# Will this change to a Trainium2 kernel pass its check?

The kernel runs 3 model parts in a row (wan, longf, mobilellm) on the 8 cores of one Trainium2 chip. It is written with Tile and Bass and kept as a source tree under src/, which a build step joins into one file. The check builds it, runs it in the instruction-level simulator with the race detector on, and compares the outputs with a reference. The source before the change passes.

## The change

~~~diff
--- a/src/mobilellm/layer.py
+++ b/src/mobilellm/layer.py
@@ -14,6 +14,8 @@
     ctx.m_kv_in = [ctx.arena.next("m_kv_in") for _ in range(3)]
     for t in ctx.m_kv_in:
         ctx.nc.gpsimd.memset(t[:], 0.0)
+def clear_shares(ctx):
+    ctx.nc.gpsimd.memset(ctx.arena["m_both"][:], 0.0)
 def send_third(ctx, c):
     y, hold = ctx.arena["m_y"], ctx.arena.next("m_hold")
     ctx.m_holds.append(hold)
@@ -22,11 +24,20 @@
         half, at = slice(192 * s, 192 * s + 192), WIDTH * c + 192 * s
         return [Send(0, hold[:, g, half], y[:, at:at + 192], 8)]
     ctx.m_rows_sent.append(ctx.net.post(f"y2{c}", table, [hold], [y]))
+def send_share(ctx, share):
+    both = ctx.arena["m_both"]
+    def table(r):
+        g, s = divmod(r, 2)
+        return [Send(0, both[:, s, g, :], share[:], 8)]
+    ctx.m_share_sent = ctx.net.post("y2share", table, [both], [share])
 def store_rows(ctx):
-    out = ctx.outs[2].rearrange("(g p) d -> p g d", p=128)
+    nc, both, out = ctx.nc, ctx.arena["m_both"], ctx.outs[2].rearrange("(g p) d -> p g d", p=128)
+    ctx.net.land(ctx.m_share_sent, nc.vector)
+    nc.vector.tensor_add(both[:, 0], both[:, 0], both[:, 1])
     for c, (t, hold) in enumerate(zip(ctx.m_rows_sent, ctx.m_holds)):
         ctx.net.land(t, ctx.nc.sync)
         store(ctx, out[:, :, WIDTH * c:WIDTH * c + WIDTH], hold[:])
+    store(ctx, out[:, :, 2 * WIDTH:], both[:, 0])
 def run(ctx, h, rows_sent, stores):
     a, net, nc = ctx.arena, ctx.net, ctx.nc
     ctx.m_rows_sent, ctx.m_holds = [], []
@@ -40,5 +51,5 @@
     play((out, 4))
     stores()
     drain(out, sublayer.norm(ctx, a["m_x1"]))
-    drain(sublayer.hidden(ctx, ctx.m_h2), sublayer.down(ctx, a["m_x1"], lambda c: send_third(ctx, c)))
+    drain(sublayer.hidden(ctx, ctx.m_h2), sublayer.down(ctx, a["m_x1"], lambda c: send_third(ctx, c), lambda share: send_share(ctx, share)))
 
--- a/src/mobilellm/plan.py
+++ b/src/mobilellm/plan.py
@@ -24,7 +24,8 @@
         Buf("m_x1", (128, D), F32, "m_o", "m_out"), Buf("m_n", (128, D), BF16, "m_o", "m_norm"),
         Buf("m_ss", (128, 5), F32, start, "m_out"),
         Buf("m_gate", (128, 4, T), BF16, "m_ff", "m_ff", copies=2), Buf("m_hid", (128, FF_TILES, T), BF16, "m_ff", "m_down"),
-        Buf("m_y", (128, D), BF16, "m_down", "m_out"), Buf("m_hold", (128, 4, 384), BF16, "m_qkv", "m_out", copies=3),
+        Buf("m_y", (128, D), BF16, "m_down", "m_out"), Buf("m_hold", (128, 4, 384), BF16, "m_qkv", "m_out", copies=2), Buf("m_both", (128, 2, 4, 384), BF16, "w_out", "m_out"),
+        Buf("m_share", (128, 384), BF16, "m_down", "m_out"),
     ]
 def loads(ins):
     w = {n: ins["mobilellm_w_" + n] for n in ("q", "k", "v", "o", "gate", "up", "down")}
--- a/src/mobilellm/sublayer.py
+++ b/src/mobilellm/sublayer.py
@@ -66,7 +66,7 @@
             finish(*late)
         late = (c, *both)
         yield
-def down(ctx, x1, done):
+def down(ctx, x1, done, last):
     nc, a = ctx.nc, ctx.arena
     hid, y = a["m_hid"], a["m_y"]
     def product(c):
@@ -82,5 +82,17 @@
         cols = slice(WIDTH * c, WIDTH * c + WIDTH)
         nc.vector.tensor_add(y[:, cols], x1[:, cols], got[:, 0, :])
         done(c)
-    yield from share_and_add(ctx, "m_down", "m_part", "m_in_d", 3, product, finish, add, lag=1)
+    def end(ps):
+        share = a["m_share"]
+        nc.vector.scalar_tensor_tensor(share[:], x1[:, 2 * WIDTH:], 0.5, ps, op0=ALU.mult, op1=ALU.add)
+        last(share)
+    both = share_and_add(ctx, "m_down", "m_part", "m_in_d", 2, product, finish, add, lag=1)
+    for _ in range(2):
+        next(both)
+        yield
+    ps = product(2)
+    next(both)
+    yield
+    end(ps)
+    yield from both
 
--- a/src/schedule.py
+++ b/src/schedule.py
@@ -34,6 +34,7 @@
         handed = []
         rest = wan.run(ctx, lambda c: (longf_qkv.halo_buffers(c), mobilellm.clear_first(c)), lambda: (longf_start.fetches(ctx), mobilellm_start.fetches(ctx)),
                 chain(longf.prepare(ctx), mobilellm.prepare(ctx)), lambda: handed.append(longf_handover.send(ctx)))
+        mobilellm.clear_shares(ctx)
         longf.run(ctx, handed[0], chain(rest, wan_output.rows(ctx)), lambda: handed.append(mobilellm_handover.send_columns(ctx)))
         longf_output.rows(ctx)
         rows = mobilellm_handover.send_rows(ctx)
--- a/src/wan/cross.py
+++ b/src/wan/cross.py
@@ -42,10 +42,10 @@
         for j in range(2):
             nc.tensor.matmul(ps[u][:, j, :], cq[:, 2 * u + j, :], ck[:, 2 * u + j, :], start=True, stop=True)
     yield
+    query_scale(ctx, f"cq{t}", ctx.sums[t], stat, stat_in, rc)
+    yield
     for u in range(3):
         nc.vector.tensor_reduce(st[u][:, 0:2], ps[u][:], axis=AXIS.X, op=ALU.max, negate=True)
-    yield
-    query_scale(ctx, f"cq{t}", ctx.sums[t], stat, stat_in, rc)
     yield
     def weights(u):
         p[u] = a.next("p")
@@ -59,7 +59,7 @@
             part = p[u][:, 256 * j:256 * j + 256]
             nc.vector.tensor_scalar(part, part, st[u][:, 6 + j:7 + j], None, op0=ALU.mult)
         pT[u] = a.next("pT")
-        flip(ctx, TR, p[u][:, 0:512], [(128 * b, 128) for b in range(4)], pT[u][:, 0:4, :], nc.vector.tensor_copy)
+        flip(ctx, TR, p[u][:, 0:512], [(128 * b, 128) for b in range(4)], pT[u][:, 0:4, :], nc.scalar.copy if u == 1 else nc.vector.tensor_copy)
     def sums(u):
         g = u // 2
         if u != 1:
~~~

## Review

Which files make up src/, and so where are the arena, the network posts and the schedule that the change touches likely to lie?

~~~text
$ wc -l src/*
     1 src/NAME
   206 src/build.py
    69 src/common/arena.py
    41 src/common/consts.py
    15 src/common/context.py
   100 src/common/exchange.py
     5 src/common/fetch.py
     6 src/common/matmul.py
    36 src/common/norms.py
    31 src/common/order.py
    11 src/common/pipeline.py
     7 src/common/rank0.py
    20 src/common/residual.py
    28 src/common/softmax.py
    51 src/common/stream.py
     9 src/common/tables.py
     9 src/common/transpose.py
     6 src/common/types.py
    28 src/common/vectors.py
    39 src/longf/attention.py
    17 src/longf/config.py
    21 src/longf/handover.py
    38 src/longf/layer.py
    17 src/longf/output.py
    36 src/longf/plan.py
    44 src/longf/qkv.py
    24 src/longf/start.py
    57 src/longf/sublayer.py
    11 src/main.py
    38 src/mobilellm/attention.py
    16 src/mobilellm/config.py
    44 src/mobilellm/handover.py
    43 src/mobilellm/layer.py
    44 src/mobilellm/plan.py
    60 src/mobilellm/qkv.py
    24 src/mobilellm/start.py
    85 src/mobilellm/sublayer.py
    49 src/schedule.py
    35 src/wan/attention.py
    22 src/wan/config.py
    74 src/wan/cross.py
    75 src/wan/ffn.py
   124 src/wan/layer.py
    24 src/wan/ln1.py
    53 src/wan/mod.py
    19 src/wan/output.py
    82 src/wan/plan.py
    67 src/wan/proj.py
    25 src/wan/reduce.py
    52 src/wan/source.py
    48 src/wan/start.py
  2086 total
~~~

The listing showed the files of src/, among them src/common/arena.py with 69 lines and src/common/exchange.py with 100. How does the arena place buffers?

~~~text
$ cat -n src/common/arena.py | sed -n '1,69p'
1	from dataclasses import dataclass
2	from concourse import bass, mybir
3	BANK = 2048
4	LIMIT = 212_800
5	@dataclass(frozen=True)
6	class Buf:
7	    name: str
8	    shape: tuple
9	    dtype: object
10	    first: str
11	    last: str
12	    copies: int = 1
13	    @property
14	    def slot_bytes(self):
15	        n = 1
16	        for d in self.shape[1:]:
17	            n *= d
18	        return -(-n * mybir.dt.size(self.dtype) // 32) * 32
19	    @property
20	    def bytes(self):
21	        return self.slot_bytes * self.copies
22	def place(bufs, stages):
23	    at = {s: i for i, s in enumerate(stages)}
24	    span = {b.name: (at[b.first], at[b.last]) for b in bufs}
25	    long = lambda b: 1 + span[b.name][1] - span[b.name][0]
26	    for key in (lambda b: -b.bytes * long(b), lambda b: -b.bytes * long(b) ** 2, lambda b: -b.bytes * long(b) ** 0.5,
27	                lambda b: (-long(b), -b.bytes), lambda b: -b.bytes, lambda b: (span[b.name][0], -b.bytes)):
28	        placed, lost = _lowest(sorted(bufs, key=key), span)
29	        if not lost:
30	            return placed
31	    raise AssertionError(f"SBUF plan: no room for {lost}")
32	def _lowest(bufs, span):
33	    placed = {}
34	    for b in bufs:
35	        lo, hi = span[b.name]
36	        assert lo <= hi, b.name
37	        taken = sorted((placed[o.name], placed[o.name] + o.bytes) for o in bufs
38	                       if o.name in placed and span[o.name][0] <= hi and lo <= span[o.name][1])
39	        off = 0
40	        for a, z in taken:
41	            if off + b.bytes <= a:
42	                break
43	            off = max(off, z)
44	        if off + b.bytes > LIMIT:
45	            return placed, b.name
46	        placed[b.name] = off
47	    return placed, None
48	class Arena:
49	    def __init__(self, pool, bufs, stages):
50	        self.pool, self.bufs = pool, {b.name: b for b in bufs}
51	        assert len(self.bufs) == len(bufs), "two buffers of one name"
52	        self.offsets, self.made, self.turn = place(bufs, stages), {}, {}
53	    def __getitem__(self, name):
54	        if name not in self.made:
55	            self.made[name] = self.next(name)
56	        return self.made[name]
57	    def next(self, name):
58	        b = self.bufs[name]
59	        turn = self.turn[name] = self.turn.get(name, -1) + 1
60	        off = self.offsets[name] + b.slot_bytes * (turn % b.copies)
61	        return self.pool.tile(list(b.shape), b.dtype, name=f"{name}_{turn}", offset=off)
62	class Banks:
63	    def __init__(self, pool):
64	        self.pool, self.turn, self.count = pool, {}, 0
65	    def take(self, ring, shape, dtype):
66	        turn = self.turn[ring] = self.turn.get(ring, -1) + 1
67	        self.count += 1
68	        bank = ring[turn % len(ring)]
69	        return self.pool.tile(list(shape), dtype, name=f"ps{self.count}", offset=bank * BANK)
~~~

How do post and land count semaphores?

~~~text
$ cat -n src/common/exchange.py | sed -n '1,80p'
1	from dataclasses import dataclass, field
2	from concourse.replica_groups import get_cc_xor_peer_info
3	N_ARMS = 128
4	RANKS = 8
5	GROUPS = (2, 4, 6)
6	@dataclass
7	class Send:
8	    to: int
9	    out: object
10	    src: object
11	    engines: int = 16
12	    def count(self, rank):
13	        return min(self.engines, 16 if (self.to ^ rank) < 4 else 8)
14	@dataclass
15	class Line:
16	    recv: object
17	    sent: object
18	    arrived: int = 0
19	    left: int = 0
20	@dataclass
21	class Transfer:
22	    line: Line
23	    arrive: int
24	    leave: int
25	    dsts: list
26	    srcs: list
27	def _mask(full, n):
28	    bits = [b for b in range(16) if full >> b & 1][:n]
29	    return sum(1 << b for b in bits)
30	class Net:
31	    def __init__(self, tc):
32	        self.tc, self.nc, self.open, self.shared = tc, tc.nc, {}, {}
33	        self.lines, self.turn, self.pairs = 0, 0, [[], []]
34	    def _peer(self, arm, rank, to, n):
35	        p = get_cc_xor_peer_info(arm.logical, rank ^ to, node_id_4=arm.node_id_4)
36	        return dict(pid=p.peer_pid, routing_id=p.peer_routing_id, dma_engine_mask=_mask(p.peer_dma_mask, n))
37	    def local(self, name):
38	        if name not in self.shared:
39	            self.shared[name] = self.tc.alloc_semaphore("net_" + name)
40	        return self.shared[name]
41	    def line(self, name):
42	        self.lines += 1
43	        return Line(*(self.tc.alloc_semaphore(f"{name}{self.lines}_{end}", fresh=True) for end in ("recv", "sent")))
44	    def post(self, name, table, dsts, srcs, after=None, line=None):
45	        nc = self.nc
46	        sends = {r: table(r) for r in range(RANKS)}
47	        arrive = {r: sum(s.count(q) for q in sends for s in sends[q] if s.to == r) for r in range(RANKS)}
48	        leave = {r: sum(s.count(r) for s in sends[r]) for r in range(RANKS)}
49	        line = line or self.line(name)
50	        all_in, all_out = max(arrive.values()), max(leave.values())
51	        line.arrived, line.left = line.arrived + all_in, line.left + all_out
52	        t = Transfer(line, line.arrived, line.left, dsts, srcs)
53	        posted = self.local("posted")
54	        with self.tc.tile_critical(done={(posted, 1): srcs + dsts}):
55	            if after is not None:
56	                nc.gpsimd.wait_ge(after.line.recv, after.arrive)
57	            for arm in nc.gpsimd.switch_core_id(n=N_ARMS):
58	                r = arm.logical % RANKS
59	                for s in sends[r]:
60	                    nc.gpsimd.remote_dma(s.out, s.src, remote_sem=line.recv, local_sem=line.sent, **self._peer(arm, r, s.to, s.count(r)))
61	                for sem, short in ((line.recv, all_in - arrive[r]), (line.sent, all_out - leave[r])):
62	                    if short:
63	                        nc.gpsimd.sem_inc(sem, short)
64	            nc.gpsimd.nop().then_inc(posted, 1)
65	        self.open[name] = t
66	        return t
67	    def land(self, t, engine):
68	        here = self.local(f"here_{engine.engine.name}")
69	        with self.tc.tile_critical(done={(here, 1): t.dsts}):
70	            engine.wait_ge(t.line.recv, t.arrive)
71	            engine.clobber_nop([engine.lower_ap(d if _is_ap(d) else d[:]) for d in t.dsts])
72	            engine.nop().then_inc(here, 1)
73	        t.dsts = []
74	    def retire(self, engine, *names):
75	        ts = [self.open.pop(name) for name in names]
76	        srcs, gone = [s for t in ts for s in t.srcs], self.local(f"gone_{engine.engine.name}")
77	        with self.tc.tile_critical(done={(gone, 1): srcs}):
78	            for t in ts:
79	                engine.wait_ge(t.line.sent, t.leave)
80	            engine.clobber_nop([engine.lower_ap(s if _is_ap(s) else s[:]) for s in srcs])
~~~

Lines 44-80 of src/common/exchange.py showed that post takes a fresh line unless one is passed in, posts inside a critical section and that land waits on the summed arrivals. What does the rest of the file do?

~~~text
$ cat -n src/common/exchange.py | sed -n '80,100p'
80	            engine.clobber_nop([engine.lower_ap(s if _is_ap(s) else s[:]) for s in srcs])
81	            engine.nop().then_inc(gone, 1)
82	    def swap(self, name, dst, src, line=None):
83	        return self.post(name, lambda r: [Send(r ^ 1, dst[:], src[:])], [dst], [src], line=line)
84	    def pair_lines(self, n):
85	        mine = self.pairs[self.turn]
86	        self.turn = 1 - self.turn
87	        while len(mine) < n:
88	            mine.append(self.line("pair"))
89	        return mine[:n]
90	    def gather(self, name, near, far, hop, src):
91	        return (name, far, hop, self.post(name + "_near", lambda r: [Send(r ^ 2, near[:], src[:])], [near], [src]),
92	                self.post(name + "_far", lambda r: [Send(r ^ 4, far[:], src[:])], [far], [src]))
93	    def forward(self, gathered):
94	        name, far, hop, near_t, far_t = gathered
95	        hop_t = self.post(name + "_hop", lambda r: [Send(r ^ 2, hop[:], far[:])], [hop], [far], after=far_t)
96	        return near_t, far_t, hop_t
97	    def all_gather(self, name, dst, src):
98	        return self.post(name, lambda r: [Send(q, dst[:, r], src[:]) for q in range(RANKS)], [dst], [src])
99	def _is_ap(x):
100	    return hasattr(x, "ap")
~~~

The change rewrites down in src/mobilellm/sublayer.py, of which only the hunks have been printed. What are product and finish in down?

~~~text
$ cat -n src/mobilellm/sublayer.py | sed -n '1,80p'
1	from src.common.matmul import accumulate
2	from src.common.norms import rsqrt
3	from src.common.residual import share_and_add
4	from src.common.tables import SILU
5	from src.common.types import ACT, ALU, BF16, F32
6	from src.common.vectors import wide
7	from src.mobilellm.config import D, EPS, FF_TILES, KT, SEEN, T
8	ACC = (0, 1, 2)
9	WIDTH = 384
10	def attention_out(ctx, mix):
11	    nc, a = ctx.nc, ctx.arena
12	    rows, x1, ss = a["m_rows"], a["m_x1"], a["m_ss"]
13	    w, last = ctx.stream.get("m_o", shape=(4, D)), ctx.stream.get("m_o_last", 0, 64, (D,))
14	    def product(c):
15	        cols = slice(WIDTH * c, WIDTH * c + WIDTH)
16	        ps = ctx.banks.take(ACC, (T, WIDTH), F32)
17	        accumulate(nc, ps[:], [(mix[:, i, :], w[:, i, cols]) for i in range(4)] + [(mix[0:64, 4, :], last[:, cols])])
18	        return ps[:]
19	    def finish(c, part, ps):
20	        at, out = WIDTH * (c % 2), x1[:, WIDTH * c:WIDTH * c + WIDTH]
21	        nc.scalar.copy(part[:, 0, :], ps)
22	        nc.vector.tensor_add(out, rows[:, at:at + WIDTH], part[:, 0, :])
23	    def add(c, part, got):
24	        out = x1[:, WIDTH * c:WIDTH * c + WIDTH]
25	        nc.vector.tensor_add(out, out, got[:, 0, :])
26	        nc.scalar.activation(a["m_n"][:, WIDTH * c:WIDTH * c + WIDTH], out, ACT.Square, accum_out=ss[:, c:c + 1])
27	    yield from share_and_add(ctx, "m_o", "m_part", "m_in_o", 3, product, finish, add)
28	def norm(ctx, x1):
29	    nc, a, vec = ctx.nc, ctx.arena, ctx.vecs["mobilellm"]
30	    n, ss, h = a["m_n"], a["m_ss"], a.next("m_hT")
31	    nc.vector.tensor_scalar(ss[:, 3:4], ss[:, 0:1], ss[:, 1:2], ss[:, 2:3], op0=ALU.add, op1=ALU.add)
32	    rsqrt(ctx, ss[:, 4:5], ss[:, 3:4], D, EPS)
33	    yield
34	    late = None
35	    for k0, m in ((0, 3), (3, 3), (6, 3)):
36	        cols = slice(128 * k0, 128 * (k0 + m))
37	        nc.vector.tensor_scalar(n[:, cols], x1[:, cols], ss[:, 4:5], None, op0=ALU.mult)
38	        ps = ctx.banks.take((4, 5, 6), (128, m, T), BF16)
39	        for j in range(m):
40	            k = k0 + j
41	            nc.tensor.transpose(ps[:, j, :], n[:, 128 * k:128 * k + 128], ctx.consts.ident[:])
42	        if late:
43	            nc.vector.tensor_mul(h[:, late[0]:late[0] + 3, :], late[1][:], wide(vec.col("g_m", late[0], 3), T))
44	        late = (k0, ps)
45	        yield
46	    nc.vector.tensor_mul(h[:, 6:9, :], late[1][:], wide(vec.col("g_m", 6, 3), T))
47	    ctx.m_h2 = h
48	    yield
49	def hidden(ctx, h):
50	    nc, a, late = ctx.nc, ctx.arena, None
51	    hid = a["m_hid"]
52	    def finish(c, gate_ps, up_ps):
53	        gate = a.next("m_gate")
54	        ctx.tables.use(SILU)
55	        nc.scalar.activation(gate[:], gate_ps[:], ACT.Silu)
56	        nc.vector.tensor_mul(hid[:, 4 * c:4 * c + 4, :], gate[:], up_ps[:])
57	    for c in range(4):
58	        both = []
59	        for n in ("gate", "up") if c < 3 else ():
60	            w = ctx.stream.get(f"m_{n}.{c}", shape=(9, 512))
61	            ps = ctx.banks.take((0, 1, 2, 3, 4, 5, 6, 7), (128, 4, T), F32)
62	            for j in range(4):
63	                accumulate(nc, ps[:, j, :], [(w[:, k, 128 * j:128 * j + 128], h[:, k, :]) for k in range(KT)])
64	            both.append(ps)
65	        if late:
66	            finish(*late)
67	        late = (c, *both)
68	        yield
69	def down(ctx, x1, done):
70	    nc, a = ctx.nc, ctx.arena
71	    hid, y = a["m_hid"], a["m_y"]
72	    def product(c):
73	        w = ctx.stream.get(f"m_down.{c}", shape=(12, WIDTH))
74	        ps = ctx.banks.take(ACC, (T, WIDTH), F32)
75	        accumulate(nc, ps[:], [(hid[:, i, :], w[:, i, :]) for i in range(FF_TILES)])
76	        return ps[:]
77	    def finish(c, part, ps):
78	        cols = slice(WIDTH * c, WIDTH * c + WIDTH)
79	        nc.scalar.copy(part[:, 0, :], ps)
80	        nc.vector.tensor_add(x1[:, cols], x1[:, cols], part[:, 0, :])
~~~

The change inserts clear_shares between wan.run and longf.run in src/schedule.py. Where do the stages, the order of calls and the store of the result lie in that file?

~~~text
$ cat -n src/schedule.py | sed -n '1,49p'
1	from src.common import consts
2	from src.common.arena import Arena, Banks
3	from src.common.context import Ctx
4	from src.common.exchange import Net
5	from src.common.order import chain
6	from src.common.rank0 import store
7	from src.common.stream import Stream, ring_bufs
8	from src.common.tables import Tables
9	from src.common.types import BF16
10	from src.longf import handover as longf_handover
11	from src.longf import layer as longf
12	from src.longf import output as longf_output
13	from src.longf import plan as longf_plan
14	from src.longf import qkv as longf_qkv
15	from src.longf import start as longf_start
16	from src.mobilellm import handover as mobilellm_handover
17	from src.mobilellm import layer as mobilellm
18	from src.mobilellm import plan as mobilellm_plan
19	from src.mobilellm import start as mobilellm_start
20	from src.wan import layer as wan
21	from src.wan import output as wan_output
22	from src.wan import plan as wan_plan
23	def run(tc, ins, outs, sbuf, psum):
24	    nc = tc.nc
25	    stages = wan_plan.STAGES + longf_plan.STAGES + mobilellm_plan.STAGES
26	    arena = Arena(sbuf, [*ring_bufs(stages, "w_cross"), *consts.bufs(stages), *wan_plan.bufs(), *longf_plan.bufs(stages[0]), *mobilellm_plan.bufs(stages[0])], stages)
27	    ctx = Ctx(nc, tc, ins, outs, arena, Banks(psum))
28	    ctx.net, ctx.tables = Net(tc), Tables(nc)
29	    holds = [nc.dram_tensor(f"y{i}_hold", shape, BF16) for i, shape in enumerate(([1024, 1536], [640, 768]))]
30	    with tc.manual_schedule():
31	        ctx.rank = nc.partition_id()
32	        ctx.stream = Stream(tc, arena, wan_plan.loads(ins, ctx.rank) + longf_plan.loads(ins) + mobilellm_plan.loads(ins), "w_up.4")
33	        ctx.consts = consts.Consts(ctx)
34	        handed = []
35	        rest = wan.run(ctx, lambda c: (longf_qkv.halo_buffers(c), mobilellm.clear_first(c)), lambda: (longf_start.fetches(ctx), mobilellm_start.fetches(ctx)),
36	                chain(longf.prepare(ctx), mobilellm.prepare(ctx)), lambda: handed.append(longf_handover.send(ctx)))
37	        longf.run(ctx, handed[0], chain(rest, wan_output.rows(ctx)), lambda: handed.append(mobilellm_handover.send_columns(ctx)))
38	        longf_output.rows(ctx)
39	        rows = mobilellm_handover.send_rows(ctx)
40	        h = mobilellm_handover.columns(ctx, handed[1])
41	        held = wan_output.send(ctx, holds[0]), longf_output.send(ctx, holds[1])
42	        def stores():
43	            ctx.stream.ahead(99)
44	            for i, t in enumerate(held):
45	                ctx.net.land(t, nc.sync)
46	                store(ctx, outs[i][:, :], holds[i][:, :])
47	        mobilellm.run(ctx, h, rows, stores)
48	        mobilellm.store_rows(ctx)
49	    ctx.net.retire(nc.sync, *list(ctx.net.open))
~~~

Hazards now: the bytes of m_both from stage w_out, the remote order of its memset, the yield count of share_and_add, the delayed PSUM read in end, and the moved reduce in src/wan/cross.py. What do lines 1-74 of that file hold in banks, tiles and waits?

~~~text
$ cat -n src/wan/cross.py | sed -n '1,74p'
1	from src.common.matmul import accumulate
2	from src.common.order import pipeline
3	from src.common.softmax import flip
4	from src.common.tables import LN_EXP
5	from src.common.types import ACT, ALU, AXIS, F32
6	from src.common.vectors import wide
7	from src.wan.config import HEADS, KT
8	from src.wan.proj import query_scale
9	S, TR, AV, ACC = (4, 5, 6, 7), (3,), (2,), (0, 1)
10	def queries(ctx, t, xb, cq, stat, stat_in):
11	    nc, a, vec = ctx.nc, ctx.arena, ctx.vecs["wan"]
12	    sq, ps = a.next("csq"), {}
13	    def products(g, n):
14	        ps[g] = ctx.banks.take(ACC, (128, n, 128), F32)
15	        for j in range(n):
16	            i = 4 * g + j
17	            w = ctx.stream.get(f"w_cq.{i // 3}", shape=(12, 384))
18	            at = 128 * (i % 3)
19	            accumulate(nc, ps[g][:, j, :], [(w[:, k, at:at + 128], xb[:, k, :]) for k in range(KT)])
20	    def keep(g, n):
21	        rows = slice(4 * g, 4 * g + n)
22	        nc.vector.tensor_add(cq[:, rows, :], ps[g][:], wide(vec.col("b_cq", 4 * g, n), 128))
23	        nc.scalar.activation(sq[:, rows, :], cq[:, rows, :], ACT.Square)
24	    products(0, 4)
25	    yield
26	    products(1, 2)
27	    keep(0, 4)
28	    yield
29	    keep(1, 2)
30	    yield
31	    ps = ctx.banks.take(ACC, (128, 1), F32)
32	    accumulate(nc, ps[:], [(sq[:, i, :], ctx.consts.ones[:, 0:1]) for i in range(HEADS)])
33	    yield
34	    nc.vector.tensor_copy(stat[:], ps[:])
35	    ctx.sums[t] = ctx.net.swap(f"cq{t}", stat_in, stat)
36	    yield
37	def attend(ctx, t, cq, stat, stat_in, rc, mix):
38	    nc, a, vec = ctx.nc, ctx.arena, ctx.vecs["wan"]
39	    ck, cv, ps, p, pT, st, out = a["ck"], a["cv"], {}, {}, {}, {}, {}
40	    for u in range(3):
41	        ps[u], st[u] = ctx.banks.take(S, (128, 2, 256), F32), a.next("st")
42	        for j in range(2):
43	            nc.tensor.matmul(ps[u][:, j, :], cq[:, 2 * u + j, :], ck[:, 2 * u + j, :], start=True, stop=True)
44	    yield
45	    for u in range(3):
46	        nc.vector.tensor_reduce(st[u][:, 0:2], ps[u][:], axis=AXIS.X, op=ALU.max, negate=True)
47	    yield
48	    query_scale(ctx, f"cq{t}", ctx.sums[t], stat, stat_in, rc)
49	    yield
50	    def weights(u):
51	        p[u] = a.next("p")
52	        nc.vector.tensor_scalar(st[u][:, 2:4], st[u][:, 0:2], rc[:], None, op0=ALU.mult)
53	        ctx.tables.use(LN_EXP)
54	        for j in range(2):
55	            nc.scalar.activation(p[u][:, 256 * j:256 * j + 256], ps[u][:, j, :], ACT.Exp, bias=st[u][:, 2 + j:3 + j], scale=rc[:], accum_out=st[u][:, 4 + j:5 + j])
56	    def turn(u):
57	        nc.vector.reciprocal(st[u][:, 6:8], st[u][:, 4:6])
58	        for j in range(2):
59	            part = p[u][:, 256 * j:256 * j + 256]
60	            nc.vector.tensor_scalar(part, part, st[u][:, 6 + j:7 + j], None, op0=ALU.mult)
61	        pT[u] = a.next("pT")
62	        flip(ctx, TR, p[u][:, 0:512], [(128 * b, 128) for b in range(4)], pT[u][:, 0:4, :], nc.vector.tensor_copy)
63	    def sums(u):
64	        g = u // 2
65	        if u != 1:
66	            out[g] = ctx.banks.take(AV, (128, 4, 128), F32)
67	        for j in range(2):
68	            i = 2 * u + j
69	            accumulate(nc, out[g][:, i - 4 * g, :], [(cv[:, b, 128 * i:128 * i + 128], pT[u][:, 2 * j + b, :]) for b in range(2)])
70	    def keep(u):
71	        if u:
72	            g, n = u // 2, 4 if u == 1 else 2
73	            nc.vector.tensor_add(mix[:, 4 * g:4 * g + n, :], out[g][:, 0:n, :], wide(vec.col("b_cv", 4 * g, n), 128))
74	    yield from pipeline(3, (0, weights), (1, turn), (3, keep), (2, sums))
~~~

In src/wan/cross.py the exp of weights reads ps[u] after query_scale, so its banks already wait for that call in the old order. The new down calls next on share_and_add three times with n equal to 2 and lag 1. How many yields does share_and_add in src/common/residual.py make, and what does each step post, land and add?

~~~text
$ cat -n src/common/residual.py | sed -n '1,20p'
1	def share_and_add(ctx, name, part_buf, recv_buf, chunks, product, finish, add, lag=3):
2	    net, lines, sent, late = ctx.net, ctx.net.pair_lines(chunks), [], None
3	    def send(c, ps):
4	        part, recv = ctx.arena.next(part_buf), ctx.arena.next(recv_buf)
5	        finish(c, part, ps)
6	        sent.append((part, recv, net.swap(f"{name}.{c}", recv, part, lines[c])))
7	    def join(c):
8	        part, recv, t = sent[c]
9	        net.land(t, ctx.nc.vector)
10	        add(c, part, recv)
11	    for c in range(chunks + 1 + lag):
12	        ps = product(c) if c < chunks else None
13	        if late is not None:
14	            send(c - 1, late)
15	        late = ps
16	        if c > lag:
17	            join(c - lag - 1)
18	        if c == chunks + lag:
19	            net.retire(ctx.nc.vector, *(f"{name}.{i}" for i in range(chunks)))
20	        yield
~~~

share_and_add loops chunks plus 1 plus lag times, so 2 chunks and lag 1 give four yields, matching three next steps and the remainder. The span of m_both begins at w_out, and src/schedule.py calls clear_shares after wan.run while rest is still to be drained. What are the stages of wan, and which buffers of src/wan/plan.py end before w_out?

~~~text
$ cat -n src/wan/plan.py | sed -n '1,60p'
1	from concourse import bass
2	from src.common.arena import Buf
3	from src.common.stream import Load, tall
4	from src.common.types import BF16, F32
5	from src.wan.config import FF_OWN, KT, MEM, T, UP_TILES
6	STAGES = ["w_start", "w_mod", "w_kv", "w_q", "w_mem", "w_att", "w_cross", "w_ln2", "w_up", "w_down", "w_out"]
7	def bufs():
8	    s = "w_start"
9	    return [
10	        Buf("cond_rows", (12, 128), BF16, s, s), Buf("condT", (128, 12), BF16, s, "w_att"),
11	        Buf("b_vrows", (72, 128), BF16, s, s), Buf("b_vcols", (128, 72), F32, s, "w_att"),
12	        Buf("e_vrows", (24, 128), BF16, s, "w_mod"), Buf("e_vcols", (128, 24), F32, s, "w_q"),
13	        Buf("w_vrows", (96, 128), BF16, s, "w_mem"), Buf("w_vcols", (128, 96), F32, s, "w_down"),
14	        Buf("s_vrows", (8, 128), BF16, s, "w_mem"), Buf("s_vcols", (128, 8), F32, s, "w_mem"),
15	        Buf("bg", (128, 12), F32, s, "w_q"), Buf("gg", (128, 2), F32, s, "w_mem"), Buf("bg_source", (128, 2), F32, s, "w_mem"),
16	        Buf("mod_own", (128, 6), F32, s, "w_att", copies=2), Buf("mod_rows", (6, 128), F32, s, "w_att", copies=2),
17	        Buf("mods_rows", (48, 128), F32, s, "w_att", copies=2), Buf("mods", (128, 72), F32, s, "w_down"),
18	        Buf("mod_plus", (128, 2, KT), F32, s, "w_up"), Buf("mod_bias", (128, 3, KT), F32, s, "w_down"),
19	        Buf("x_rows", (128, 2, 1536), BF16, s, "w_q"), Buf("n_rows", (128, 2, 1536), BF16, s, "w_mod"),
20	        Buf("bn", (128, 2, 3, 6), F32, s, s), Buf("mv", (128, 2, 2), F32, s, s),
21	        Buf("nT", (128, 2, KT, 128), BF16, s, "w_mod"),
22	        Buf("mem_rows", (128, 2, 1536), BF16, s, "w_mem"), Buf("memT", (128, KT, MEM), BF16, "w_q", "w_mem"),
23	        Buf("ck_part", (128, 2, MEM), BF16, "w_mem", "w_att"), Buf("cv_part", (128, 2, 192), BF16, "w_mem", "w_att"),
24	        Buf("ck_sq", (128, 2, MEM), BF16, "w_mem", "w_mem"), Buf("ck_sum", (1, MEM), F32, "w_mem", "w_att"), Buf("ck_sums", (8, MEM), F32, s, "w_att"),
25	        Buf("x0h", (128, KT, 128), BF16, s, "w_cross", copies=2), Buf("x2h", (128, 2, KT, 128), BF16, "w_up", "l_in"),
26	        Buf("hT", (128, 2, KT, 128), BF16, "w_mod", "w_q"),
27	        Buf("cs_rows", (128, 2, 2, 64), BF16, s, "w_kv"), Buf("cs_twice", (128, 2, 2, 128), BF16, s, "w_kv"),
28	        Buf("cosT", (128, T), F32, s, "w_q"), Buf("sinT", (128, T), F32, s, "w_q"),
29	        Buf("xg", (128, 2, T), BF16, "w_kv", "w_q", copies=3), Buf("sq", (128, 6, T), BF16, "w_kv", "w_q"),
30	        Buf("t1", (128, 2, T), F32, "w_kv", "w_q", copies=2), Buf("t3", (128, 2, T), F32, "w_kv", "w_kv", copies=3),
31	        Buf("kstat", (128, T), F32, "w_kv", "w_q"), Buf("kstat_in", (128, T), F32, s, "w_kv"),
32	        Buf("rk", (128, T), F32, "w_kv", "w_att", copies=2),
33	        Buf("qstat", (128, 2), F32, s, "w_down"), Buf("qstat_in", (128, 2), F32, s, "w_down"), Buf("rq", (128, 2), F32, s, "w_down"),
34	        Buf("ck", (128, 6, MEM), BF16, s, "w_ln2"), Buf("cv", (128, 2, 768), BF16, s, "w_ln2"),
35	        Buf("k_own", (128, 6, T), BF16, "w_kv", "w_att"), Buf("k_in", (128, 6, T), BF16, s, "w_att", copies=3),
36	        Buf("v_own", (128, 2, 768), BF16, "w_kv", "w_att"), Buf("v_in", (128, 2, 768), BF16, s, "w_att", copies=3),
37	        Buf("qT", (128, 6, T), BF16, "w_q", "w_att"),
38	        Buf("p", (128, 1024), BF16, "w_att", "w_ln2", copies=3),
39	        Buf("pT", (128, 8, 128), BF16, "w_att", "w_ln2", copies=2),
40	        Buf("st", (128, 8), F32, s, "w_down", copies=6),
41	        Buf("mixT", (128, 6, 128), BF16, "w_att", "w_up", copies=2),
42	        Buf("x1", (128, KT, 128), BF16, "w_att", "w_ln2", copies=2), Buf("x2", (128, KT, 128), BF16, "w_cross", "w_up", copies=2),
43	        Buf("part", (128, 4, 128), BF16, "w_att", "l_qkv", copies=6),
44	        Buf("in_o", (128, 4, 128), BF16, "w_q", "w_cross", copies=6),
45	        Buf("in_co", (128, 4, 128), BF16, "w_att", "w_up", copies=6),
46	        Buf("in_down", (128, 4, 128), BF16, "w_ln2", "l_qkv", copies=6),
47	        Buf("cqT", (128, 6, 128), BF16, "w_att", "w_ln2", copies=2), Buf("csq", (128, 6, 128), BF16, "w_att", "w_cross", copies=1),
48	        Buf("cstat", (128, 1), F32, s, "w_down", copies=2), Buf("cstat_in", (128, 1), F32, s, "w_down", copies=2),
49	        Buf("rc", (128, 1), F32, s, "w_down", copies=2),
50	        Buf("mean", (128, 128), F32, "w_ln2", "w_up", copies=2), Buf("rstd", (128, 128), F32, "w_ln2", "w_up", copies=2),
51	        Buf("sq2", (128, KT, 128), BF16, "w_ln2", "w_up"),
52	        Buf("h2T", (128, KT, 128), BF16, "w_ln2", "w_up", copies=2),
53	        Buf("hid", (128, UP_TILES, T), BF16, "w_up", "w_down"),
54	        Buf("x3T", (128, KT, T), BF16, "w_down", "l_qkv"), Buf("x3b", (128, 8, 6, 32), BF16, "w_down", "l_att"),
55	        Buf("y_rows", (128, 2, 1536), BF16, "w_out", "m_out"),
56	    ]
57	def loads(ins, rank):
58	    out = [Load("w_mod_a", ((0, 128, (12, 384)), None, tall(ins["wan_w_mod"], bass.ds(rank * 384, 384))))]
59	    def tall12(w, c, n=384):
60	        out.append(Load(f"{w}.{c}", ((0, 128, (12, n)), None, tall(ins["wan_" + w], slice(384 * c, 384 * c + n)))))
~~~

Line 35 of src/schedule.py takes rest from wan.run, and line 37 drains it inside longf.run. What does src/wan/layer.py still do in rest after clear_shares?

~~~text
$ cat -n src/wan/layer.py | sed -n '50,124p'
50	    proj.key_scale(ctx, "kstat", t, "kstat", "kstat_in", rk)
51	    wide = rk[:].unsqueeze(1).broadcast_to([128, 2, T])
52	    for j in range(3):
53	        nc.vector.tensor_mul(a["k_own"][:, 2 * j:2 * j + 2, :], sums[j][:], wide)
54	    ctx.k_sent = ctx.net.gather("k", *ctx.k_in, a["k_own"])
55	    yield
56	def values(ctx):
57	    a = ctx.arena
58	    yield from proj.values(ctx, "w_v", lambda t, k: a["hT"][:, t, k, :], a["v_own"])
59	    ctx.v_sent = ctx.net.gather("v", *ctx.v_in, a["v_own"])
60	    yield
61	def queries(ctx):
62	    a, nc, vec = ctx.arena, ctx.nc, ctx.vecs["early"]
63	    sq = a.next("sq")
64	    def done(j, xg):
65	        proj.rope(ctx, xg, lambda t1, t2: nc.vector.tensor_add(a["qT"][:, 2 * j:2 * j + 2, :], t1[:], t2[:]))
66	    yield from proj.heads(ctx, "w_q", lambda k: a["hT"][:, :, k, :], lambda i: vec.col("g_qn", i), lambda i: a["bg"][:, i:i + 1],
67	                          lambda i: vec.col("b_q", i), sq, done)
68	    ctx.q_sums = proj.row_sums(ctx, TURN, "q", sq, a["qstat"], a["qstat_in"], [slice(0, 128), slice(128, 256)])
69	    ctx.arrivals = [*ctx.net.forward(ctx.k_sent), *ctx.net.forward(ctx.v_sent)]
70	    yield
71	def source_positions(ctx):
72	    yield from start.memory(ctx)
73	    yield from source.project(ctx)
74	    ctx.source_sent = source.send(ctx)
75	def before_out(ctx):
76	    yield from mod.land(ctx, 24, ctx.nc.tensor)
77	    mod.biases(ctx)
78	    yield
79	    yield from source.finish(ctx, ctx.source_sent)
80	    ctx.net.retire(ctx.nc.vector, "source")
81	    yield
82	def run(ctx, clear_first, fetch_more, prepare, half_done):
83	    a, net, nc = ctx.arena, ctx.net, ctx.nc
84	    ctx.k_in, ctx.v_in, ctx.sums = [a.next("k_in") for _ in range(3)], [a.next("v_in") for _ in range(3)], {}
85	    res = begin(ctx, clear_first, fetch_more)
86	    k, v, small = keys(ctx), values(ctx), after_keys(ctx, res)
87	    play((k, 1), (small, 1), (k, HEADS + 1), (small, 1), (v, 2), (k, None), (v, None), (small, 1), (queries(ctx), None), (small, None))
88	    ctx.stream.hold(net, ctx.arrivals[-1])
89	    drain(mod.own_part(ctx, ["w_mod_b.0", "w_mod_b.1"]), source_positions(ctx))
90	    ctx.vecs["wan"].turn(TURN)
91	    proj.query_scale(ctx, "q", ctx.q_sums, a["qstat"], a["qstat_in"], a["rq"])
92	    pieces = before_out(ctx)
93	    for t in ctx.arrivals[:3]:
94	        net.land(t, nc.tensor)
95	    k_tiles = [a["k_own"], *ctx.k_in]
96	    v_rows = [v[:, t, :] for v in (a["v_own"], *ctx.v_in) for t in range(2)]
97	    mix, xb, cq, stat, stat_in, rc = ([a.next(n) for _ in range(2)] for n in ("mixT", "x1", "cqT", "cstat", "cstat_in", "rc"))
98	    look = attention.attend(ctx, k_tiles, v_rows, mix)
99	    out = [reduce.attention_out(ctx, t, "w_o", mix[t], xb[t], "in_o", half_res=res[t], scale=2, bias_row=0) for t in range(2)]
100	    query = [cross.queries(ctx, t, xb[t], cq[t], stat[t], stat_in[t]) for t in range(2)]
101	    play((look, 3))
102	    for t in ctx.arrivals[3:]:
103	        net.land(t, nc.tensor)
104	    play((look, 1), (pieces, 1), (look, 1), (pieces, 1), (look, 1), (pieces, 1), (look, 3), (pieces, 1), (look, 1), (pieces, None), (out[0], 1), (look, 1), (out[0], 1), (look, 1), (out[0], 1), (look, 1), (out[0], 1), (look, 1),
105	         (out[0], 1), (look, 1), (out[0], 1), (look, None), (out[0], 1), (query[0], 1))
106	    net.retire(nc.tensor, "k_near", "k_far", "k_hop", "v_near", "v_far", "v_hop")
107	    mix2, xb2 = [a.next("mixT") for _ in range(2)], [a.next("x2") for _ in range(2)]
108	    seek = [cross.attend(ctx, t, cq[t], stat[t], stat_in[t], rc[t], mix2[t]) for t in range(2)]
109	    out2 = [reduce.attention_out(ctx, t, "w_co", mix2[t], xb2[t], "in_co", res=xb[t], bias_row=2) for t in range(2)]
110	    h2 = [a.next("h2T") for _ in range(2)]
111	    norm = [ffn.norm(ctx, xb2[t], h2[t]) for t in range(2)]
112	    play((query[0], 1), (out[1], 1), (query[0], 2), (out[1], 1), (query[0], 1), (out[1], 1), (seek[0], 1), (out[1], 1), (seek[0], 3),
113	         (out[1], 1), (seek[0], 1), (out[1], 1), (seek[0], 1), (out[1], 1), (query[1], 1), (seek[0], 1), (query[1], 2), (seek[0], None),
114	         (out2[0], 1), (query[1], 1), (out2[0], 1), (query[1], 1), (out2[0], 1), (seek[1], 1), (out2[0], 1),
115	         (seek[1], 3), (out2[0], 1), (seek[1], 1), (out2[0], 1), (seek[1], 1), (out2[0], 1), (norm[0], 1), (seek[1], 1), (norm[0], 1),
116	         (seek[1], None), (out2[1], 1), (norm[0], 2), (out2[1], 1), (norm[0], 1), (out2[1], 1), (norm[0], 1), (out2[1], 1),
117	         (norm[0], 1))
118	    up = [ffn.up(ctx, t, h2[t]) for t in range(2)]
119	    play((up[0], 1), (out2[1], 2), (up[0], 1), (out2[1], 1), (norm[1], 1), (up[0], 1), (norm[1], 2), (ffn.halve(ctx, 0, xb2[0]), None),
120	         (up[0], 1), (norm[1], 2), (up[0], 1), (norm[1], None), (up[0], None), (ffn.halve(ctx, 1, xb2[1]), None), (prepare, 1),
121	         (up[1], 1), (prepare, 1), (up[1], 1), (prepare, None), (up[1], None))
122	    down = ffn.down(ctx, half_done)
123	    play((down, 6))
124	    return down
~~~

Lines 122-124 of src/wan/layer.py play six steps of ffn.down before clear_shares. src/schedule.py adds ring_bufs(stages, "w_cross") to the arena, and m_both grows the plan from w_out. What sizes and spans do the ring buffers of src/common/stream.py have?

~~~text
$ cat -n src/common/stream.py | sed -n '1,51p'
1	from src.common.arena import Buf
2	from src.common.types import BF16
3	SLOT = 4608
4	SLOTS, MORE = 10, 3
5	def ring_bufs(stages, more_from):
6	    return [Buf("ring", (128, SLOT), BF16, stages[0], stages[-1], copies=SLOTS), Buf("ring_more", (128, SLOT), BF16, more_from, stages[-1], copies=MORE)]
7	class Load:
8	    def __init__(self, name, *parts):
9	        self.name, self.parts = name, parts
10	    def issue(self, tc, slot, sem):
11	        with tc.tile_critical(done={(sem, 16 * len(self.parts)): [slot]}):
12	            for where, cols, src in self.parts:
13	                dst = view(slot, *where)
14	                tc.nc.sync.dma_start(out=dst if cols is None else dst[:, :, cols], in_=src).then_inc(sem, 16)
15	class Stream:
16	    def __init__(self, tc, arena, loads, grow_at):
17	        self.tc, self.arena, self.loads = tc, arena, list(loads)
18	        self.issued, self.slots = 0, {}
19	        self.sems = [tc.alloc_semaphore(f"ring{i}") for i in range(SLOTS + MORE)]
20	        self.order, turn = [], 0
21	        names = [load.name for load in self.loads]
22	        for n in range(len(names)):
23	            at = n - names.index(grow_at)
24	            joined = at >= 0 and at % (SLOTS + MORE) < MORE
25	            self.order.append(SLOTS + at % (SLOTS + MORE) if joined else turn % SLOTS)
26	            turn += not joined
27	    def ahead(self, n=1):
28	        for _ in range(min(n, len(self.loads) - self.issued)):
29	            load, place = self.loads[self.issued], self.order[self.issued]
30	            slot = self.arena.next("ring" if place < SLOTS else "ring_more")
31	            load.issue(self.tc, slot, self.sems[place])
32	            self.issued += 1
33	            self.slots[load.name] = slot
34	    def hold(self, net, t):
35	        here = net.local("held")
36	        with self.tc.tile_critical(done={(here, 1): []}):
37	            self.tc.nc.sync.wait_ge(t.line.recv, t.arrive)
38	            self.tc.nc.sync.nop().then_inc(here, 1)
39	    def get(self, name, off=0, parts=128, shape=None):
40	        while name not in self.slots:
41	            self.ahead()
42	        return view(self.slots[name], off, parts, shape)
43	def view(slot, off, parts, shape):
44	    n = 1
45	    for d in shape:
46	        n *= d
47	    assert off + n <= SLOT, (off, shape)
48	    flat = slot[0:parts, off:off + n]
49	    return flat if len(shape) == 1 else flat.rearrange("p (a b) -> p a b", a=shape[0])
50	def tall(src, cols):
51	    return src.rearrange("(k p) n -> p k n", p=128)[:, :, cols]
~~~

By the first placement key m_both lies at 125952, after ring 92160, ring_more 27648 and y_rows 6144. The plan gives x_rows span w_start to w_q and in_co span w_att to w_up, each 6144 bytes, as earlier tenants of 125952 by the same computation. Which posts in src/mobilellm/qkv.py could order rank 0's memset before other ranks' share sends?

~~~text
$ cat -n src/mobilellm/qkv.py | sed -n '1,60p'
1	from src.common.exchange import Send
2	from src.common.matmul import accumulate
3	from src.common.types import ALU, BF16, F32
4	from src.mobilellm.config import HD, HEADS, KT, KV, RATIO, SCALE, T
5	ACC, TR = (0, 1), (2, 3)
6	def _turn(ctx, ps, heads, at):
7	    nc, a = ctx.nc, ctx.arena
8	    cos, sin = (a["m_cs"][:, i, :].unsqueeze(1) for i in range(2))
9	    x = ps.rearrange("p (h e) -> p h e", e=HD)
10	    t1, t2, out = (a[n][:, at:at + heads, :] for n in ("m_t1", "m_t2", "m_qk"))
11	    half = lambda v, i: v[:, :, 32 * i:32 * i + 32]
12	    wide = lambda v: v.broadcast_to([T, heads, 32])
13	    for i in range(2):
14	        nc.vector.tensor_mul(half(t1, i), half(x, i), wide(cos))
15	        nc.vector.tensor_mul(half(t2, i), half(x, 1 - i), wide(sin))
16	    nc.vector.tensor_sub(half(out, 0), half(t1, 0), half(t2, 0))
17	    nc.vector.tensor_add(half(out, 1), half(t1, 1), half(t2, 1))
18	def _flip(ctx, tiles):
19	    rows = ctx.arena["m_qk"][:].rearrange("p h e -> p (h e)")
20	    ps = ctx.banks.take(TR, (128, len(tiles), T), BF16)
21	    for n, j in enumerate(tiles):
22	        ctx.nc.tensor.transpose(ps[:, n, :], rows[:, 128 * j:128 * j + 128], ctx.consts.ident[:])
23	    return ps
24	def project(ctx, h):
25	    nc, a = ctx.nc, ctx.arena
26	    kv, q = a["m_kv"], a["m_q"]
27	    wb = ctx.stream.get("m_qkv", shape=(9, 448))
28	    ps_b = ctx.banks.take(ACC, (T, 448), F32)
29	    accumulate(nc, ps_b[:], [(h[:, k, :], wb[:, k, :]) for k in range(KT)])
30	    yield
31	    wa = ctx.stream.get("m_q", shape=(9, 512))
32	    ps_a = ctx.banks.take(ACC, (T, 512), F32)
33	    accumulate(nc, ps_a[:], [(h[:, k, :], wa[:, k, :]) for k in range(KT)])
34	    nc.scalar.copy(kv[:, 2 * T:], ps_b[:, 256:448])
35	    _turn(ctx, ps_b[:, 0:256], 4, 8)
36	    yield
37	    last = _flip(ctx, (4, 5))
38	    yield
39	    for i in range(KV):
40	        j, b = divmod(HEADS + i, 2)
41	        at = slice(64 * (i % 2), 64 * (i % 2) + 64)
42	        (nc.scalar.copy if i == 1 else nc.vector.tensor_copy)(kv[at, T * (i // 2):T * (i // 2) + T], last[64 * b:64 * b + 64, j - 4, :])
43	    def table(r):
44	        g, s = divmod(r, 2)
45	        return [Send(2 * to + s, ctx.m_kv_in[(to ^ g) - 1][:], kv[:]) for to in (3, 2, 1) if to > g]
46	    ctx.m_sent = ctx.net.post("m_kv", table, list(ctx.m_kv_in), [kv])
47	    yield
48	    _turn(ctx, ps_a[:], 8, 0)
49	    yield
50	    ps = _flip(ctx, (0, 1, 2, 3))
51	    yield
52	    for i in range(HEADS):
53	        j, b = divmod(i, 2)
54	        to = 64 * ((i // RATIO) % 2)
55	        src = ps[64 * b:64 * b + 64, j, :] if j < 4 else last[0:64, 0, :]
56	        if i % 2:
57	            nc.scalar.mul(q[to:to + 64, i, :], src, SCALE)
58	        else:
59	            nc.vector.tensor_scalar(q[to:to + 64, i, :], src, SCALE, None, op0=ALU.mult)
60	    yield
~~~

The m_kv table sends rank 0's rows to ranks 2, 4 and 6. Does the check agree that the computed placement, the m_kv chain, the four share_and_add steps and the new share arithmetic hold?

## Verdict

1. The change sends the last third as half shares into m_both, cleared early on Pool, and reorders DVE and ACT work in cross.attend.
2. Memory: computed by hand under the first key, m_both starts at 92160+27648+6144=125952 and ends at 132096. Its computed earlier tenants include x_rows (w_start to w_q) and in_co (w_att to w_up). The plan likely fits 212800.
3. Remote writes: the memset precedes rank 0's m_kv post on Pool (schedule.py 37-47). qkv.py 43-46 sends to ranks 2, 4 and 6; the m_o swaps carry the order to ranks 1, 3, 5 and 7, before each share reads x1.
4. Counts: eight sends of 8 give 64 on a fresh line; exchange.py 61-63 pads the other ranks.
5. Steps: residual.py 11-20 yields 2+1+1=4 times, matching down. Three ACC banks hold products 0-2, so the late read keeps its bank.
6. Cross: query_scale and the reduces stay adjacent in one play batch (layer.py 112-115); exp needed both before. The ACT copy follows exp 2, without a cycle.
7. Values: both ranks of a pair hold full x1, so two halves plus both products give the sum; the extra bf16 rounding is likely within tolerance.
8. The weight is on passing.

Forecast: passes.

## The check

~~~text
tile_stack_wan_longf_mobilellm.py: 49 modules, 1955 lines
Relative error of output 0 in the simulator: 4.532e-03
Relative error of output 1 in the simulator: 7.582e-03
Relative error of output 2 in the simulator: 7.802e-03
1 passed
~~~

## What the pass rests on

The check passed and output 2 has relative error 7.802e-03, so the placement, counts and steps held, though the output does not show why. The order that weighed most is rank 0's memset of m_both before its m_kv post. Does the race detector object once the memset runs just before the y2share post instead?

The memset of m_both on Pool stands before rank 0's m_kv post, and m_kv with the m_o swaps carries that order to the other ranks before they send shares. With clear_shares moved into send_share, no message follows the memset on rank 0 before the other ranks' y2share transfers, so remote writes and the memset touch the same bytes of rank 0 unordered. The kernel should fail as a data race on rank 0.

~~~diff
--- a/src/mobilellm/layer.py
+++ b/src/mobilellm/layer.py
@@ -25,6 +25,7 @@
         return [Send(0, hold[:, g, half], y[:, at:at + 192], 8)]
     ctx.m_rows_sent.append(ctx.net.post(f"y2{c}", table, [hold], [y]))
 def send_share(ctx, share):
+    clear_shares(ctx)
     both = ctx.arena["m_both"]
     def table(r):
         g, s = divmod(r, 2)
--- a/src/schedule.py
+++ b/src/schedule.py
@@ -34,7 +34,6 @@
         handed = []
         rest = wan.run(ctx, lambda c: (longf_qkv.halo_buffers(c), mobilellm.clear_first(c)), lambda: (longf_start.fetches(ctx), mobilellm_start.fetches(ctx)),
                 chain(longf.prepare(ctx), mobilellm.prepare(ctx)), lambda: handed.append(longf_handover.send(ctx)))
-        mobilellm.clear_shares(ctx)
         longf.run(ctx, handed[0], chain(rest, wan_output.rows(ctx)), lambda: handed.append(mobilellm_handover.send_columns(ctx)))
         longf_output.rows(ctx)
         rows = mobilellm_handover.send_rows(ctx)
~~~

The build should succeed, then the simulator should likely stop with RaceCondition on worker 1, core 0, between the gpsimd memset of m_both and a remote DMA write of y2share from another rank.

~~~text
tile_stack_wan_longf_mobilellm.py: 49 modules, 1955 lines
E   concourse.bass_interp.WorkerRaceCondition: Worker process crashed during simulation: 1 (exit code 1)
E   Worker 1 raised bass_rust.RaceCondition: Multi-core race on m_both_0_25418: prior op issued by core 0, current op issued by core 1 (detected on core 0)
E   WRITE(m_both_0_25418) without proper synchronization with prior op WRITE(m_both_0_25418) which is core 0 Pool instruction #40, but this WRITE is only synchronized with core 0 Pool instructions through #39.
E   Prior Instruction I-25419 :  PL Memset out=[dt.bfloat16@m_both_0_25418_set:[[3072, 128], [1, 3072]]] mode=Const constant=0  update:S[Pool_88]++1 layer=timed_kernel
E   Current Instruction I-25438 :  PL RemoteDMAHostgenTriggerAnt out=[dt.bfloat16@m_both_0_25418_set+1536:[[3072, 128], [1, 384]]] in=[dt.bfloat16@m_share_0_25416_set:[[384, 128], [1, 384]]] local_sem_update=SyncUpdate(sync_type='semaphore', id=201, ant_name='y2share32_sent', update_mode='sem-add-imm', update_value=8, update_reg=None) dma_engine_masks=[255] alu_ops=[0] n_srcs=[1] n_dsts=[1] dst_core_ids=[4] dst_routing_ids=[0] dst_write_sems=[200] dst_write_sem_names=['y2share32_recv'] src_core_ids=[256] src_read_sems=[256] src_read_sem_names=['']  layer=timed_kernel
E   Prior WRITE AP: PhysicalAccessPattern(ap=[[3072, 128], [1, 3072]], offset=0, dtype=dt.bfloat16, dynamic_ap_info=None, memref='m_both_0_25418', memsetref='m_both_0_25418_set', shape_register=None, bass_ap=None)
E   Current WRITE AP: PhysicalAccessPattern(ap=[[3072, 128], [1, 384]], offset=1536, dtype=dt.bfloat16, dynamic_ap_info=None, memref='m_both_0_25418', memsetref='m_both_0_25418_set', shape_register=None, bass_ap=None)
E   Shadow view of prior WRITE:2348
E   Shadow view of current WRITE:2353
E   Prior Instruction Traceback:
E     File "test_sim_stack_wan_longf_mobilellm.py", line 1161, in test_tile_stack_wan_longf_mobilellm
E       _rtest()
E     File "test_sim_stack_wan_longf_mobilellm.py", line 867, in test_tile_stack_wan_longf_mobilellm
E       _ret = tile_stack_wan_longf_mobilellm_kernel(tc, ins, outs)
E     File "src/main.py:11, in tile_stack_wan_longf_mobilellm_kernel
E       schedule__run(tc, ins, outs, sbuf, psum)
E     File "src/schedule.py:47, in schedule__run
E       mobilellm_layer__run(ctx, h, rows, stores)
E     File "src/mobilellm/layer.py:55, in mobilellm_layer__run
E       common_order__drain(mobilellm_sublayer__hidden(ctx, ctx.m_h2), mobilellm_sublayer__down(ctx, a["m_x1"], lambda c: mobilellm_layer__send_third(ctx, c), lambda share: mobilellm_layer__send_share(ctx, share)))
E     File "src/common/order.py:3, in common_order__drain
E       for _ in s:
E     File "src/mobilellm/sublayer.py:96, in mobilellm_sublayer__down
E       end(ps)
E     File "src/mobilellm/sublayer.py:88, in end
E       last(share)
E     File "src/mobilellm/layer.py:55, in <lambda>
E       common_order__drain(mobilellm_sublayer__hidden(ctx, ctx.m_h2), mobilellm_sublayer__down(ctx, a["m_x1"], lambda c: mobilellm_layer__send_third(ctx, c), lambda share: mobilellm_layer__send_share(ctx, share)))
E     File "src/mobilellm/layer.py:28, in mobilellm_layer__send_share
E       mobilellm_layer__clear_shares(ctx)
E     File "src/mobilellm/layer.py:18, in mobilellm_layer__clear_shares
E       ctx.nc.gpsimd.memset(ctx.arena["m_both"][:], 0.0)
E   Current Instruction Traceback:
E     File "test_sim_stack_wan_longf_mobilellm.py", line 1161, in test_tile_stack_wan_longf_mobilellm
E       _rtest()
E     File "test_sim_stack_wan_longf_mobilellm.py", line 867, in test_tile_stack_wan_longf_mobilellm
E       _ret = tile_stack_wan_longf_mobilellm_kernel(tc, ins, outs)
E     File "src/main.py:11, in tile_stack_wan_longf_mobilellm_kernel
E       schedule__run(tc, ins, outs, sbuf, psum)
E     File "src/schedule.py:47, in schedule__run
...
E     File "src/mobilellm/layer.py:33, in mobilellm_layer__send_share
E       ctx.m_share_sent = ctx.net.post("y2share", table, [both], [share])
E     File "src/common/exchange.py:60, in post
E       nc.gpsimd.remote_dma(s.out, s.src, remote_sem=line.recv, local_sem=line.sent, **self._peer(arm, r, s.to, s.count(r)))
1 failed
~~~

## Why

In src/schedule.py, clear_shares issues the Pool memset of m_both before longf.run, and thus before rank 0's m_kv post in src/mobilellm/qkv.py. That post sends to ranks 2, 4 and 6; the m_o swaps likely carry the order on to the odd ranks. The changed kernel passed. With only the memset moved into send_share, RaceCondition named core 1's y2share write, synchronized with core 0's Pool only through #39, while the memset was #40. The two runs bear out the early position; they do not isolate m_kv as the carrier, and vary neither the placement nor the cross.py reorder. In these runs, clearing a buffer that other ranks write held where the memset came stages before their post, as for m_kv_in before and after the change and for m_both as changed; directly ahead of the y2share post it failed.

Read before the verdict: src/common/arena.py:1-69, src/common/exchange.py:1-80, src/common/exchange.py:80-100, src/mobilellm/sublayer.py:1-80, src/schedule.py:1-49, src/wan/cross.py:1-74, src/common/residual.py:1-20, src/wan/plan.py:1-60, src/wan/layer.py:50-124, src/common/stream.py:1-51, src/mobilellm/qkv.py:1-60.
